# Will this change to a Trainium2 kernel pass its check?

The kernel runs 3 model parts in a row (internvit, dcn, santa) on the 8 cores of one Trainium2 chip. It is written with Tile and Bass and kept as a source tree under src/, which a build step joins into one file. The check builds it, runs it in the instruction-level simulator with the race detector on, and compares the outputs with a reference. The source before the change passes.

## The change

~~~diff
--- a/src/common/norm.py
+++ b/src/common/norm.py
@@ -6,6 +6,17 @@
     for i in range(n):
         ins = k.nc.vector.bn_stats(st[:, i, :], x[:, i * width : (i + 1) * width])
     return f.dve.tick(ins)
+def to_rows(k, f, bank, st, out, ready):
+    n = st.shape[0]
+    f.pe.wait(ready)
+    m = f.pe.tick(k.nc.tensor.transpose(bank[0:12, 0:n], st, k.c.identf[0:n, 0:n]))
+    f.act.wait(m)
+    return f.act.tick(k.nc.scalar.copy(out, bank[0:12, 0:n])), m
+def from_rows(k, f, bank, rows):
+    n = rows.shape[2]
+    for r in range(8):
+        ins = k.nc.tensor.transpose(bank[0:n, 12 * r : 12 * r + 12], rows[:, r, :], k.c.identf[0:12, 0:12])
+    return bank[0:n, 0:96].rearrange("p (r b c) -> p r b c", r=8, b=2), f.pe.tick(ins)
 def aggregate(k, f, mv, parts):
     for out, part in zip(mv, parts, strict=True):
         ins = k.nc.vector.bn_aggr(out, part)
--- a/src/dcn/cross0.py
+++ b/src/dcn/cross0.py
@@ -68,8 +68,7 @@
         z0, z1 = c.cross(const), c.deep(const)
         f.finish(z0, k.stream.slot("c0"))
         f.finish(z1, k.stream.slot("d1"), d.yT)
-        for t, a in ((d.hsA, 96), (d.hsBC, 160), (d.ysT, 192)):
-            f.finish(f.pool.tick(k.nc.gpsimd.memset(t[:, a : a + 12], 0.0)), t)
+        f.finish(f.pool.tick(k.nc.gpsimd.memset(d.hsBC[:, 160:172], 0.0)), d.hsBC)
         f.finish(c.crossed, pp[2], d.bc0, d.pk2, d.cols2)
         f.finish(c.hidden, pp[2], d.cols2)
         for m in out[2:]:
--- a/src/dcn/cross1.py
+++ b/src/dcn/cross1.py
@@ -3,7 +3,7 @@
 from src.dcn.rows import turn_own
 from src.internvit.feed import down
 from src.internvit.mlp import share_b
-from src.common.norm import statistics
+from src.common.norm import statistics, to_rows
 from src.common.pe import accumulate, turn
 from src.common.types import ACT, ALU, LOG_EXP, P
 class Second:
@@ -46,7 +46,7 @@
     def statistics(self):
         k, f, p = self.k, self.f, self.p
         self.taken = statistics(k, f, p.st[0 : p.rows], self.turned, p.blocks, self.rows)
-        f.finish(self.taken, p.hs_tile)
+        f.finish(self.taken, p.st_tile)
     def keep(self):
         k, f, p = self.k, self.f, self.p
         f.act.wait(self.rows, self.taken)
@@ -60,9 +60,14 @@
         a.product()
         a.evacuate()
         down(k, f, m, pp[3], None, range(6, 8))
-        for step in (a.total, a.hidden, a.turn, a.statistics, a.keep):
+        for step in (a.total, a.hidden, a.turn, a.statistics):
             step()
         out, _ = share(k, f, d.parts[1], pp[1:3])
+        f.pe.wait(a.summed)
+        rows, turned = to_rows(k, f, pp[0][:, 1, :], d.stA[0:96, :], d.stTA[0:12, :], a.taken)
+        f.finish(rows, d.stTA, pp[0])
+        f.finish(turned, d.stA)
+        a.keep()
         done = down(k, f, m, pp[3], None, range(8, 12))
         out, shared = share(k, f, d.parts[2], pp[1:3], *out)
         f.finish(done, m.hid, pp[3], k.stream.slot("down1"), k.stream.slot("down2"))
@@ -82,10 +87,9 @@
         turned = turn_own(k, f, m.y0A, m.y0rA, s.every0["A"], pp[1][:, 1, :])
         c.within(f).product()
         c.evacuate()
-        b.within(f).product(*shared)
-        c.turn()
         f.finish(c.crossed, pp[0])
         f.finish(turned, pp[1])
-        f.finish(c.rows, pp[3])
+        for mark in shared:
+            f.finish(mark, pp[3])
     return b, c
 
--- a/src/dcn/finish.py
+++ b/src/dcn/finish.py
@@ -1,10 +1,11 @@
-from src.common.norm import aggregate, inverse_root
+from src.common.norm import aggregate, from_rows, inverse_root, to_rows
 from src.common.pe import accumulate, blocks, turn
 from src.common.types import ALU, BF16, LOG_EXP, P
-def normalize(k, f, d, p):
+def normalize(k, f, d, p, stall, *ready):
     nc, r = k.nc, slice(0, p.rows)
     xp, mv, rs = p.xp[r], p.mv[r], p.rs[r]
-    m = aggregate(k, f, [mv[:, b, :] for b in range(p.blocks)], [p.stall[r, :, b, :] for b in range(p.blocks)])
+    f.dve.wait(*ready)
+    m = aggregate(k, f, [mv[:, b, :] for b in range(p.blocks)], [stall[r, :, b, :] for b in range(p.blocks)])
     root = inverse_root(k, f, rs, mv[:, :, 1], k.c.eps5[r], m)
     f.dve.wait(m)
     for b in range(p.blocks):
@@ -22,7 +23,7 @@
     m = f.dve.tick(k.nc.vector.tensor_copy(every[0 : p.rows, 0], p.y1[0 : p.rows]))
     f.finish(m, every, p.y1)
 def rows(k, f, d, p, banks, every):
-    ready = normalize(k, f, d, p)
+    ready = normalize(k, f, d, p, p.stall)
     for b in range(p.blocks):
         m, z = deep(k, f, d, p, b, banks[b], ready)
     f.finish(m, p.xp, p.hsall_tile, p.mv, p.rs, d.gn, p.y1)
@@ -33,20 +34,22 @@
     nc, pp, p = k.nc, k.arena.pp, d.parts[0]
     with k.flows.section("dcn_tokens") as f:
         bank = [pp[0][:, i, 0:P].bitcast(BF16).rearrange("p (m q) -> p m q", m=2) for i in range(2)]
-        y1T = d.ysT[:].bitcast(BF16)[:, 0:384].rearrange("p (m t) -> p m t", m=2)
-        st3 = d.ysT[:, 192:204].rearrange("p (b c) -> p b c", b=2)
-        ready = normalize(k, f, d, p)
+        stall, s1 = from_rows(k, f, pp[2][:, 0, :], d.stTallA[0:12])
+        ready = normalize(k, f, d, p, stall, s1)
+        f.finish(s1, d.stTallA, k.c.identf)
         made = [deep(k, f, d, p, b, pp[1][:, b, :], ready) for b in range(2)]
         for b, (m, z) in enumerate(made):
             f.pe.wait(m)
             t = f.pe.tick(turn(k, [bank[b][:, i, 0:96] for i in range(2)], blocks(p.y1[0:96, b, :], 2)))
             f.dve.wait(m)
-            sm = f.dve.tick(nc.vector.bn_stats(st3[0:96, b, :], p.y1[0:96, b, :]))
+            sm = f.dve.tick(nc.vector.bn_stats(d.st3[0:96, 6 * b : 6 * b + 6], p.y1[0:96, b, :]))
             f.act.wait(t)
-            ym = f.act.tick(nc.scalar.copy(y1T[:, :, p.block(b)], bank[b][:, :, 0:96]))
-        f.finish(sm, d.ysT)
-        f.finish(ym, d.ysT, pp[0])
-        f.finish(m, pp[1], p.xp, p.hsall_tile, p.mv, p.rs, d.gn, k.c.eps5)
+            ym = f.act.tick(nc.scalar.copy(d.y1T[:, :, p.block(b)], bank[b][:, :, 0:96]))
+        s3, turned = to_rows(k, f, pp[2][:, 1, :], d.st3[0:96, :], d.st3T[0:12, :], sm)
+        f.finish(s3, d.st3T, pp[2])
+        f.finish(turned, d.st3)
+        f.finish(ym, d.y1T, pp[0])
+        f.finish(m, pp[1], p.xp, p.mv, p.rs, d.gn, k.c.eps5)
         f.finish(sm, p.y1)
         f.finish(t, p.y1, k.c.ident)
         f.finish(z, p.hsall_tile, d.bn, d.bd3, k.stream.slot("d23"))
--- a/src/dcn/parts.py
+++ b/src/dcn/parts.py
@@ -10,13 +10,19 @@
         n, tiles = self.n, "A" if name == "A" else "BC"
         total, at, st = (n, 0, 0) if name == "A" else (SHARED[0], 192 * (name == "C"), 12 * (name == "C"))
         cols = slice(at, at + n)
-        for t in ("x1h", "x1all", "d2p", "d2got", "hs", "hsall"):
+        for t in ("x1h", "x1all", "d2p", "d2got"):
             setattr(self, t + "_tile", getattr(d, t + tiles))
         self.yT = d.yT[:, :, :, column : column + per]
         x = slice(2 * at, 2 * at + 2 * n)
         self.x1h = self.x1h_tile[:, x].rearrange("p (m q) -> p m q", m=2)
         self.x1all = self.x1all_tile[:, :, x].rearrange("p r (m q) -> p r m q", m=2)
         self.d2p, self.d2got = self.d2p_tile[:, :, cols], self.d2got_tile[:, :, cols]
+        if name == "A":
+            self.hs_tile, self.hsall_tile, self.st_tile = d.h2A, d.h2allA, d.stA
+            self.h2, self.h2all, self.st = d.h2A, d.h2allA, d.stA[:].rearrange("p (b c) -> p b c", b=2)
+            return
+        self.hs_tile = self.st_tile = d.hsBC
+        self.hsall_tile = d.hsallBC
         st = slice(total // 2 + st, total // 2 + st + 6 * blocks)
         self.st = self.hs_tile[:, st].rearrange("p (b c) -> p b c", b=blocks)
         self.stall = self.hsall_tile[:, :, st].rearrange("p r (b c) -> p r b c", b=blocks)
--- a/src/dcn/plan.py
+++ b/src/dcn/plan.py
@@ -12,7 +12,11 @@
     "gn": ([256], BF16, 69632),
     "bn": ([256], BF16, 70144),
     "bd3": ([256], BF16, 70656),
-    "ysT": ([204], F32, 71168),
+    "y1T": ([2, 192], BF16, 71168),
+    "stA": ([12], F32, 71936),
+    "st3": ([12], F32, 72000),
+    "stTA": ([96], F32, 58880),
+    "st3T": ([96], F32, 65024),
     "pk2": ([128], BF16, 72192),
     "cols2": ([47], F32, 72448),
     **parts("mv", lambda n, b: [b, 2], F32, 77504, 77536, 77632),
@@ -23,12 +27,13 @@
 }
 OVER_UP = {
     "x1allBC": ([8, 640], BF16, 0),
-    "hsallA": ([8, 108], F32, 10240),
+    "h2allA": ([8, 192], BF16, 10240),
     "hsallBC": ([8, 178], F32, 13696),
     "d2gotBC": ([8, 320], BF16, 19392),
     "d2pA": ([8, 192], BF16, 24512),
     "d2pBC": ([8, 320], BF16, 27584),
 }
+OVER_WO = {"stTallA": ([8, 96], F32, 0), "st3all": ([8, 96], F32, 3072)}
 OVER_C0 = {
     **parts("x2", lambda n, b: [2, 8 * n], F32, 0, 1536, 3072),
     "xpA": ([2, 256], F32, 4096),
@@ -36,7 +41,7 @@
 }
 LATER = {
     **parts("y1", lambda n, b: [b, 256], BF16, 40960, 41984, 43008),
-    "hsA": ([108], F32, 43520),
+    "h2A": ([192], BF16, 43520),
     "hsBC": ([178], F32, 43968),
     "xpC": ([1, 256], F32, 63488),
 }
--- a/src/santa/mlp.py
+++ b/src/santa/mlp.py
@@ -3,21 +3,25 @@
 from src.common.pe import turn
 from src.common.types import BF16, P
 from src.santa.down import down
-from src.santa.up import Norm, spread, token_block, up
-def run_up(k, s, b, c):
+from src.santa.up import Norm, spread, statistics, up
+def run_up(k, d, s, b, c):
     pp, nc = k.arena.pp, k.nc
     with k.flows.section("santa_up") as f:
         for p in (b, c):
             p.within(f)
-        norm = Norm(k, f, s, spread(k, f, s, pp[2], b.evacuate), pp[2])
+        ready = statistics(k, f, s, pp[2][:, 1, 256:512], d.st3all)
+        b.product()
+        c.turn()
+        b.evacuate()
+        norm = Norm(k, f, s, spread(k, f, s, pp[2], *ready), pp[2])
         banks = [pp[i // 2][:, i % 2, :].rearrange("p (m q) -> p m q", m=2) for i in range(4)]
         between = {2: [b.turn], 3: [c.statistics, b.statistics], 5: [c.keep, b.keep]}
         between[10] = [lambda: b.total(b.kept), lambda: c.total(c.kept), b.hidden, c.hidden]
         hid, done = up(k, f, s, norm, banks, between)
-        tokens = s.ys[:].bitcast(BF16).rearrange("p r c -> p (r c)")
+        blocks = s.yall[:].rearrange("p r m t -> p (r m) t")
         for i in range(2):
-            m = f.dve.tick(nc.vector.tensor_copy(s.res[:, i, :], tokens[:, bass.ds(k.pid // 2 * 408 + k.pid % 2 * 192 + 1632 * i, 192)]))
-        f.finish(m, s.res, s.ys)
+            m = f.dve.tick(nc.vector.tensor_copy(s.res[:, i : i + 1, :], blocks[:, bass.ds(k.pid + 8 * i, 1), :]))
+        f.finish(m, s.res, s.yall)
         f.finish(norm.last, pp[2], s.mv)
         f.finish(norm.h[15], s.tt, s.rs, k.c.eps5)
         f.finish(hid, pp[0], pp[1], s.hid, k.tail.cols)
@@ -40,11 +44,11 @@
         for n in range(4):
             b, g = n // 2, n % 2
             bank = pp[n // 2][:, n % 2, :].bitcast(BF16)[0:96, :]
-            blocks = [token_block(s, j)[:, 96 * b : 96 * b + 96] for j in range(8 * g, 8 * g + 8)]
+            blocks = [s.yall[:, j // 2, j % 2, 96 * b : 96 * b + 96] for j in range(8 * g, 8 * g + 8)]
             t = f.pe.tick(turn(k, [bank[:, P * i : P * i + P] for i in range(8)], blocks))
             lane, copy = ((f.dve, nc.vector.tensor_copy), (f.act, nc.scalar.copy))[n % 2]
             lane.wait(t)
             m = lane.tick(copy(s.every1["A"][0:96, b, 1024 * g : 1024 * g + 1024], bank))
             f.finish(m, s.every1["A"], pp[0], pp[1])
-        f.finish(t, s.ys, k.c.ident)
+        f.finish(t, s.yall, k.c.ident)
 
--- a/src/santa/plan.py
+++ b/src/santa/plan.py
@@ -8,7 +8,7 @@
     "y2b1": ([128], BF16, 58112),
     "bd": ([256], BF16, 72640),
     "hid": ([8, 192], BF16, 77824),
-    "ys": ([8, 204], F32, 81408),
+    "yall": ([8, 2, 192], BF16, 81920),
 }
 OVER_Y = {"every0A": ([8, 512], BF16, 0)}
 OVER_UP = {
--- a/src/santa/up.py
+++ b/src/santa/up.py
@@ -1,15 +1,17 @@
 from src.santa import config as cfg
-from src.common.norm import aggregate, inverse_root
-from src.common.types import ACT, ALU, BF16, GELU, P
-def token_block(s, j):
-    return s.ys[:].bitcast(BF16)[:, j // 2, 192 * (j % 2) : 192 * (j % 2) + 192]
-def spread(k, f, s, bank, beside):
+from src.common.norm import aggregate, from_rows, inverse_root
+from src.common.types import ACT, ALU, GELU, P
+def statistics(k, f, s, bank, rows):
+    stall, m = from_rows(k, f, bank, rows[0:12])
+    f.finish(m, rows)
+    f.dve.wait(m)
+    m = aggregate(k, f, [s.mv[0:96, b, :] for b in range(2)], [stall[:, :, b, :] for b in range(2)])
+    r = inverse_root(k, f, s.rs[0:96], s.mv[0:96, :, 1], k.c.eps5[0:96], m)
+    k.nc.scalar.preload_act_table_set(GELU)
+    return m, r
+def spread(k, f, s, bank, *ready):
     nc, c = k.nc, k.c
-    m = aggregate(k, f, [s.mv[0:96, b, :] for b in range(2)], [s.ys[0:96, :, 192 + 6 * b : 198 + 6 * b] for b in range(2)])
-    r = inverse_root(k, f, s.rs[0:96], s.mv[0:96, :, 1], c.eps5[0:96], m)
-    nc.scalar.preload_act_table_set(GELU)
-    beside()
-    f.pe.wait(m, r)
+    f.pe.wait(*ready)
     for i in range(2):
         for b in range(2):
             col = s.mv[0:96, b, 0:1] if i == 0 else s.rs[0:96, b : b + 1]
@@ -22,7 +24,7 @@
         k, f, s, nc, n = self.k, self.f, self.s, self.k.nc, len(self.h)
         t = s.tt[:, n % 4, :]
         f.dve.wait(self.spread, self.h[n - 4] if n > 3 else None)
-        m = f.dve.tick(nc.vector.tensor_tensor(t, token_block(s, j), self.rows[:, 0, 0:192], ALU.subtract))
+        m = f.dve.tick(nc.vector.tensor_tensor(t, s.yall[:, j // 2, j % 2, :], self.rows[:, 0, 0:192], ALU.subtract))
         f.dve.wait(m)
         m = self.last = f.dve.tick(nc.vector.tensor_tensor(t, t, self.rows[:, 1, 0:192], ALU.mult))
         f.act.wait(m)
--- a/src/schedule.py
+++ b/src/schedule.py
@@ -10,7 +10,7 @@
 from src.santa import mlp as smlp
 from src.santa.down import reduce
 from src.setup import arrivals, setup
-SEMS = 25
+SEMS = 27
 def run(k):
     v, m, d, s = setup(k)
     pp, tiles = k.arena.pp, arrivals(v, m, d, s)
@@ -40,14 +40,15 @@
     vmlp.total_a(k, m)
     line.gather((d.yT, m.y0A, "R p j q -> S p R j q"))
 def dcn(k, line, m, d, s):
-    gather = lambda n, p: line.gather((getattr(d, n + "all" + p), getattr(d, n + ("h" if n == "x1" else "") + p), "R p c -> S p R c"))
+    gather = lambda out, mine: line.gather((out, mine, "R p c -> S p R c"))
     swap = lambda p: line.swap((getattr(d, "d2got" + p), getattr(d, "d2p" + p), "R p s c -> s p R c"))
     cross0.run(k, d, m)
-    gather("x1", "A"), swap("A")
+    gather(d.x1allA, d.x1hA), swap("A")
     cross1.run_a(k, d, m)
-    gather("hs", "A"), gather("x1", "BC")
+    gather(d.stTallA[0:12], d.stTA[0:12]), gather(d.h2allA, d.h2A), gather(d.x1allBC, d.x1hBC)
     finish.run_a(k, d, s)
-    line.gather((s.ys, d.ysT, "R p c -> S p R c"))
+    gather(d.st3all[0:12], d.st3T[0:12])
+    line.gather((s.yall, d.y1T, "R p m t -> S p R m t"))
     tokens_sent = line.keep_count()
     swap("BC")
     others = cross1.others(k, d, m, s)
@@ -57,8 +58,8 @@
         k.stream.behind_sends(f, "sd3")
     vmlp.total_b(k, m)
     line.to_first(own_rows(s, m, "A"))
-    smlp.run_up(k, s, *others)
-    gather("hs", "BC")
+    smlp.run_up(k, d, s, *others)
+    gather(d.hsallBC, d.hsBC)
 def small_loads(k, f, d, s):
     b_down = k.ins[santa.N + "b_down"]
     weights.load_columns(k, f, d)
--- a/src/setup.py
+++ b/src/setup.py
@@ -7,14 +7,14 @@
 from src.internvit import plan as vplan
 from src.santa import config as santa
 from src.santa import plan as splan
-SLOTS = [*range(19), 0, 12, 9]
+SLOTS = [*range(19), 0, 11, 9]
 def setup(k):
     ins, slots = k.ins, k.stream.sems
     k.sems = SimpleNamespace(x=slots[10:14], own=[slots[14], slots[4]], w=slots[15:18], early=slots[18], late=slots[9], tail=slots[2], rows=slots[3])
     k.stream.plan(vit.loads(ins) + dcn.loads(ins) + santa.loads(ins), SLOTS)
     place, over = k.arena.place, k.arena.over_slots
     v, m, d, s = place("vit", vplan.ENTER), place("mlp", vplan.MLP), place("dcn", dplan.PLACES), place("santa", splan.PLACES)
-    more = [(d, place("dcn2", dplan.LATER)), (d, over("dcn3", dplan.OVER_UP, 2, 4)), (d, over("dcn4", dplan.OVER_C0, 10))]
+    more = [(d, place("dcn2", dplan.LATER)), (d, over("dcn3", dplan.OVER_UP, 2, 4)), (d, over("dcn4", dplan.OVER_C0, 10)), (d, over("dcn5", dplan.OVER_WO, 1))]
     more += [(s, place("santa2", splan.OVER_Y)), (s, over("santa3", splan.OVER_UP, 2, 4))]
     more += [(s, over(f"santa_{n}", places, n)) for n, places in splan.OVER_SLOTS.items()]
     for layer, tensors in more:
@@ -29,6 +29,6 @@
     k.tail = Pack(k, dcn.COLUMNS + santa.COLUMNS, d.pk2, d.cols2)
     return v, m, d, s
 def arrivals(v, m, d, s):
-    parts = [d.yT, *(getattr(d, n + p) for n in ("x1all", "d2got", "hsall") for p in ("A", "BC"))]
-    return [v.srall, v.gotA, v.gotB, m.hA1, m.hB, m.gA, m.gB, *parts, s.ys, *s.every0.values(), *s.every1.values(), s.got0, s.got1, *s.every2a, *s.every2b]
+    parts = [d.yT, *(getattr(d, n + p) for n in ("x1all", "d2got") for p in ("A", "BC")), d.h2allA, d.hsallBC, d.stTallA, d.st3all]
+    return [v.srall, v.gotA, v.gotB, m.hA1, m.hB, m.gA, m.gB, *parts, s.yall, *s.every0.values(), *s.every1.values(), s.got0, s.got1, *s.every2a, *s.every2b]
 
~~~

## Review

The diff moves the finish mark of the statistics in src/dcn/cross1.py from p.hs_tile to p.st_tile and moves a.keep behind the new to_rows call in that file. What do the second-layer class, run_a and others read, write and finish, and which waits stand ahead of each pp bank in these lines?

~~~text
$ cat -n src/dcn/cross1.py | sed -n '1,80p'
1	from src.dcn import config as cfg
2	from src.dcn.cross0 import product, share
3	from src.dcn.rows import turn_own
4	from src.internvit.feed import down
5	from src.internvit.mlp import share_b
6	from src.common.norm import statistics
7	from src.common.pe import accumulate, turn
8	from src.common.types import ACT, ALU, LOG_EXP, P
9	class Second:
10	    def __init__(self, k, d, p, product_bank, sum_bank, rows_bank):
11	        self.k, self.d, self.p = k, d, p
12	        self.z1, self.z2, self.turned = p.two(product_bank), sum_bank[:, 0 : p.n], rows_bank[0 : p.rows, 0 : 256 * p.blocks]
13	    def within(self, f):
14	        self.f = f
15	        return self
16	    def product(self, *free):
17	        k, f, p = self.k, self.f, self.p
18	        f.pe.wait(*free)
19	        self.z = product(k, f, self.z1, k.stream.view("c1"), lambda j: p.x1all[:, j // 2, j % 2, :], 16)
20	        f.finish(self.z, p.x1all_tile, k.stream.slot("c1"))
21	    def evacuate(self):
22	        k, f, p, nc = self.k, self.f, self.p, self.k.nc
23	        f.dve.wait(self.z)
24	        for m in range(2):
25	            t = f.dve.tick(nc.vector.scalar_tensor_tensor(p.x2[:, m, :], self.z1[:, m, :], k.tail.col(cfg.N + "b_c1", m), p.own[:, m, :], ALU.add, ALU.mult))
26	        f.dve.wait(t)
27	        self.read = t
28	        self.crossed = f.dve.tick(nc.vector.tensor_add(p.x2[:], p.x2[:], p.x1[:]))
29	        f.finish(self.crossed, p.x1, p.own, p.x2, self.d.cols2)
30	    def total(self, *free):
31	        k, f, p = self.k, self.f, self.p
32	        f.pe.wait(*free)
33	        self.shares = f.pe.tick(accumulate(k, self.z2, ((k.c.ident[:], p.d2got[:, r, :]) for r in range(8))))
34	        f.finish(self.shares, p.d2got_tile)
35	    def hidden(self):
36	        k, f, p = self.k, self.f, self.p
37	        f.act.wait(self.shares)
38	        self.summed = f.act.tick(k.nc.scalar.activation(p.h2[:], self.z2, ACT.Relu, bias=k.tail.col(cfg.N + "b_d2", 0)))
39	        f.finish(self.summed, p.hs_tile, self.d.cols2)
40	    def turn(self, *free):
41	        k, f, p = self.k, self.f, self.p
42	        f.pe.wait(self.crossed, *free)
43	        out = [self.turned[:, 256 * b + P * m : 256 * b + P * m + P] for b in range(p.blocks) for m in range(2)]
44	        self.rows = f.pe.tick(turn(k, out, [p.x2[:, m, p.block(b)] for b in range(p.blocks) for m in range(2)], exact=True))
45	        f.finish(self.rows, p.x2, k.c.identf)
46	    def statistics(self):
47	        k, f, p = self.k, self.f, self.p
48	        self.taken = statistics(k, f, p.st[0 : p.rows], self.turned, p.blocks, self.rows)
49	        f.finish(self.taken, p.hs_tile)
50	    def keep(self):
51	        k, f, p = self.k, self.f, self.p
52	        f.act.wait(self.rows, self.taken)
53	        self.kept = f.act.tick(k.nc.scalar.copy(p.xp[0 : p.rows].rearrange("p b c -> p (b c)"), self.turned))
54	        f.finish(self.kept, p.xp)
55	def run_a(k, d, m):
56	    pp = k.arena.pp
57	    with k.flows.section("dcn_second_a") as f:
58	        k.nc.scalar.preload_act_table_set(LOG_EXP)
59	        a = Second(k, d, d.parts[0], pp[0][:, 0, :], pp[0][:, 1, :], pp[0][:, 0, :]).within(f)
60	        a.product()
61	        a.evacuate()
62	        down(k, f, m, pp[3], None, range(6, 8))
63	        for step in (a.total, a.hidden, a.turn, a.statistics, a.keep):
64	            step()
65	        out, _ = share(k, f, d.parts[1], pp[1:3])
66	        done = down(k, f, m, pp[3], None, range(8, 12))
67	        out, shared = share(k, f, d.parts[2], pp[1:3], *out)
68	        f.finish(done, m.hid, pp[3], k.stream.slot("down1"), k.stream.slot("down2"))
69	        for o in out[2:]:
70	            f.finish(o, pp[1], pp[2])
71	        for mark in (a.summed, a.kept):
72	            f.finish(mark, pp[0])
73	        f.finish(shared, k.stream.slot("d23"), k.c.ident)
74	def others(k, d, m, s):
75	    pp = k.arena.pp
76	    b = Second(k, d, d.parts[1], *[pp[3][:, 0, :]] * 3)
77	    c = Second(k, d, d.parts[2], pp[0][:, 0, :], *[pp[3][:, 1, :]] * 2)
78	    with k.flows.section("dcn_others") as f:
79	        done = down(k, f, m, pp[3], None, range(12, 16))
80	        f.finish(done, m.hid, k.stream.slot("down3"))
~~~

Line 45 of src/dcn/cross1.py releases identf at the row turn and line 49 releases p.hs_tile at the statistics, while the diff adds a transpose that reads identf. Line 40 has optional waits. Where are finish, tick, wait, section, place, over and over_slots defined, so that the meaning of a release can be read?

~~~text
$ grep -rnE 'def |^class ' src/common
src/common/params.py:2:class Pack:
src/common/params.py:3:    def __init__(self, k, names, raw, cols, colsb=None):
src/common/params.py:9:    def load(self, f, lane, sem):
src/common/params.py:15:    def turn(self, f, loaded, psum, lane):
src/common/params.py:24:    def col(self, name, i=0):
src/common/params.py:27:    def block(self, name, n):
src/common/params.py:29:    def colb(self, name, i=0):
src/common/norm.py:3:def statistics(k, f, st, x, n, *ready):
src/common/norm.py:9:def aggregate(k, f, mv, parts):
src/common/norm.py:13:def inverse_root(k, f, rs, var, eps, ready, scale=1.0):
src/common/norm.py:19:def column_sums(k, f, out, x, ready):
src/common/norm.py:22:def center(k, f, c, x, sums, width, sq, helper, *ready):
src/common/arena.py:13:class Arena:
src/common/arena.py:14:    def __init__(self, nc, stack):
src/common/arena.py:23:    def over_slots(self, layer, places, slot, n=1):
src/common/arena.py:25:    def _at(self, name, free, dtype, offset):
src/common/arena.py:27:    def place(self, layer, places, area=WORK_AT, limit=WORK_BYTES):
src/common/flow.py:4:class Lane:
src/common/flow.py:5:    def __init__(self, eng, sem, section):
src/common/flow.py:7:    def tick(self, ins):
src/common/flow.py:11:    def wait(self, *marks):
src/common/flow.py:16:class Flow:
src/common/flow.py:17:    def __init__(self, done, lanes, section):
src/common/flow.py:21:    def load(self, lane, sem, out, in_):
src/common/flow.py:25:    def finish(self, mark, *tensors):
src/common/flow.py:27:    def end(self, *tensors, lanes=ENGINES):
src/common/flow.py:31:class Flows:
src/common/flow.py:32:    def __init__(self, tc):
src/common/flow.py:39:    def section(self, name):
src/common/stream.py:1:class Stream:
src/common/stream.py:2:    def __init__(self, tc, arena):
src/common/stream.py:7:    def plan(self, loads, slots):
src/common/stream.py:11:    def slot(self, key):
src/common/stream.py:13:    def view(self, key, part=0):
src/common/stream.py:19:    def issue(self, flow, upto, credit=None):
src/common/stream.py:28:    def behind_sends(self, flow, upto):
src/common/stream.py:32:    def ready(self, lane, key):
src/common/consts.py:16:def make(k):
src/common/exchange.py:6:class Group:
src/common/exchange.py:7:    def __init__(self, sem):
(63 lines in all)
~~~

The listing shows Lane, Flow and Flows in src/common/flow.py, Arena in src/common/arena.py and Stream in src/common/stream.py, but no bodies. The question on release rests on src/common/flow.py: does finish record one mark per tensor, and what makes a later section wait for it, identf included?

~~~text
$ cat -n src/common/flow.py | sed -n '1,75p'
1	from contextlib import contextmanager
2	ENGINES = ("pe", "act", "dve", "pool", "sp")
3	SETS = 3
4	class Lane:
5	    def __init__(self, eng, sem, section):
6	        self.eng, self.sem, self.section, self.n, self.seen = eng, sem, section, 0, {}
7	    def tick(self, ins):
8	        ins.then_inc(self.sem, 1)
9	        self.n += 1
10	        return (self.sem, self.n, self.section)
11	    def wait(self, *marks):
12	        for mark in marks:
13	            if mark is not None and mark[2] == self.section and self.seen.get(id(mark[0]), 0) < mark[1]:
14	                self.seen[id(mark[0])] = mark[1]
15	                self.eng.wait_ge(mark[0], mark[1])
16	class Flow:
17	    def __init__(self, done, lanes, section):
18	        self.done, self.lanes, self.section, self.loads = done, lanes, section, {}
19	        for name, lane in lanes.items():
20	            setattr(self, name, lane)
21	    def load(self, lane, sem, out, in_):
22	        lane.eng.dma_start(out=out, in_=in_).then_inc(sem, 16)
23	        self.loads[sem] = self.loads.get(sem, 0) + 16
24	        return (sem, self.loads[sem], self.section)
25	    def finish(self, mark, *tensors):
26	        self.done.setdefault(mark[:2], []).extend(t[:] for t in tensors)
27	    def end(self, *tensors, lanes=ENGINES):
28	        for name in lanes:
29	            if self.lanes[name].n:
30	                self.finish((self.lanes[name].sem, self.lanes[name].n), *tensors)
31	class Flows:
32	    def __init__(self, tc):
33	        nc = tc.nc
34	        self.tc, self.count = tc, 0
35	        self.engines = dict(pe=nc.tensor, act=nc.scalar, dve=nc.vector, pool=nc.gpsimd, sp=nc.sync)
36	        shared = dict(pool=tc.alloc_semaphore("pool"), sp=None)
37	        self.sems = [shared | {e: tc.alloc_semaphore(f"{e}{i}") for e in ENGINES[:3]} for i in range(SETS)]
38	    @contextmanager
39	    def section(self, name):
40	        sems = self.sems[self.count % SETS]
41	        self.count += 1
42	        done = {}
43	        flow = Flow(done, {e: Lane(self.engines[e], sems[e], self.count) for e in ENGINES}, self.count)
44	        with self.tc.tile_critical(name=name, done=done):
45	            yield flow
46	            for lane in flow.lanes.values():
47	                if lane.n:
48	                    done.setdefault((lane.sem, lane.n), [])
49	            for sem, n in flow.loads.items():
50	                done.setdefault((sem, n), [])
~~~

The listing placed Arena at line 13 of src/common/arena.py, without its bodies. The diff adds an overlay on slot 1 and new places in the work area. How do place, over_slots and _at compute an address, what is WORK_BYTES, and does anything there check for overlap?

~~~text
$ cat -n src/common/arena.py | sed -n '1,45p'
1	from types import SimpleNamespace
2	from concourse import mybir
3	from src.common.types import BF16, F32, P
4	SLOTS, SLOT_BYTES = 15, 8192
5	CONST_BYTES = 1536
6	LATE_SLOTS, LATE_AT = 4, 8192
7	RING_AT = 0
8	CONST_AT = RING_AT + SLOTS * SLOT_BYTES
9	WORK_AT = CONST_AT + CONST_BYTES
10	WORK_BYTES = 86 * 1024
11	TOTAL = WORK_AT + WORK_BYTES
12	SIZE = {F32: 4, BF16: 2}
13	class Arena:
14	    def __init__(self, nc, stack):
15	        self.nc = nc
16	        base = -(-nc.sbuf_base // 32) * 32
17	        stack.enter_context(nc.sbuf_tensor("arena", [P, TOTAL + 32], mybir.dt.uint8))
18	        assert base + TOTAL <= nc.sbuf_usable_end
19	        self.base = base
20	        self.ring = [self._at(f"ring{i}", [SLOT_BYTES // 2], BF16, RING_AT + i * SLOT_BYTES) for i in range(SLOTS)]
21	        self.ring += [self._at(f"ring{SLOTS + i}", [SLOT_BYTES // 2], BF16, WORK_AT + LATE_AT + i * SLOT_BYTES) for i in range(LATE_SLOTS)]
22	        self.pp = [nc.alloc_psum_tensor(f"pp{i}", [P, 2, 512], F32) for i in range(4)]
23	    def over_slots(self, layer, places, slot, n=1):
24	        return self.place(layer, places, RING_AT + slot * SLOT_BYTES, n * SLOT_BYTES)
25	    def _at(self, name, free, dtype, offset):
26	        return self.nc.alloc_sbuf_tensor_at(name, [P, *free], dtype, offset=self.base + offset)
27	    def place(self, layer, places, area=WORK_AT, limit=WORK_BYTES):
28	        out = SimpleNamespace()
29	        for name, (free, dtype, offset) in places.items():
30	            size = SIZE[dtype]
31	            for n in free:
32	                size *= n
33	            assert offset % 32 == 0 and offset + size <= limit, (layer, name, offset, size)
34	            setattr(out, name, self._at(f"{layer}_{name}", free, dtype, area + offset))
35	        return out
~~~

src/common/flow.py records tensors under a tick mark and passes them to tile_critical. Line 21 of src/common/arena.py places ring slots 15 to 18 inside the work area from byte 8192 to 40960, and the assert of place in line 33 checks only alignment and limit. From the SEMS and gather hunks: what is the order in lines 1 to 80 of src/schedule.py, and what surrounds the sends?

~~~text
$ cat -n src/schedule.py | sed -n '1,80p'
1	import concourse.bass as bass
2	from src.common import consts
3	from src.common.types import P
4	from src.dcn import cross0, cross1, finish, weights
5	from src.internvit import enter, half_b, ln1, qkv
6	from src.internvit import mlp as vmlp
7	from src.internvit.attend import Attend
8	from src.outputs import store
9	from src.santa import config as santa
10	from src.santa import mlp as smlp
11	from src.santa.down import reduce
12	from src.setup import arrivals, setup
13	SEMS = 25
14	def run(k):
15	    v, m, d, s = setup(k)
16	    pp, tiles = k.arena.pp, arrivals(v, m, d, s)
17	    att = Attend(k, v, (pp[0], pp[3]), [pp[2][:, i, :] for i in range(2)], [pp[1][:, i, :] for i in range(2)])
18	    ln1.padding(k, v)
19	    consts.make(k)
20	    with k.x.line(SEMS, [t[:] for t in tiles]) as line:
21	        internvit(k, line, v, m, d, s, att)
22	        dcn(k, line, m, d, s)
23	        tokens(k, line, m, d, s)
24	def internvit(k, line, v, m, d, s, att):
25	    ln1.statistics(k, v, lambda f, *ready: qkv.prepare(k, f, v, *ready))
26	    line.gather((v.srall[0 : ln1.ROWS], v.sr[0 : ln1.ROWS], "R p c -> S p R c"))
27	    ln1.own_rows(k, v)
28	    enter.run(k, v, att)
29	    enter.to_owners(line, v.mixa, v.gotA)
30	    line.settle()
31	    half_b.run(k, v, m, att)
32	    line.to_sibling(m.hA1[:], m.hA[:])
33	    enter.to_owners(line, v.mixb, v.gotB)
34	    line.settle()
35	    vmlp.first(k, v, m, lambda f: weights.fold(k, f), lambda f: small_loads(k, f, d, s))
36	    line.to_sibling(m.hB[:, 1], m.hB[:, 0])
37	    line.settle()
38	    line.to_sibling(m.gA[:], m.sA[:])
39	    vmlp.second_up(k, m)
40	    vmlp.total_a(k, m)
41	    line.gather((d.yT, m.y0A, "R p j q -> S p R j q"))
42	def dcn(k, line, m, d, s):
43	    gather = lambda n, p: line.gather((getattr(d, n + "all" + p), getattr(d, n + ("h" if n == "x1" else "") + p), "R p c -> S p R c"))
44	    swap = lambda p: line.swap((getattr(d, "d2got" + p), getattr(d, "d2p" + p), "R p s c -> s p R c"))
45	    cross0.run(k, d, m)
46	    gather("x1", "A"), swap("A")
47	    cross1.run_a(k, d, m)
48	    gather("hs", "A"), gather("x1", "BC")
49	    finish.run_a(k, d, s)
50	    line.gather((s.ys, d.ysT, "R p c -> S p R c"))
51	    tokens_sent = line.keep_count()
52	    swap("BC")
53	    others = cross1.others(k, d, m, s)
54	    line.to_sibling(m.gB[:], m.sB[:])
55	    line.settle(tokens_sent)
56	    with k.flows.section("santa_load") as f:
57	        k.stream.behind_sends(f, "sd3")
58	    vmlp.total_b(k, m)
59	    line.to_first(own_rows(s, m, "A"))
60	    smlp.run_up(k, s, *others)
61	    gather("hs", "BC")
62	def small_loads(k, f, d, s):
63	    b_down = k.ins[santa.N + "b_down"]
64	    weights.load_columns(k, f, d)
65	    own = [(s.bd[:, P * i : P * i + P], b_down[bass.ds(k.spid * P + 1024 * i, P)]) for i in range(2)]
66	    f.finish(weights.load_rows(k, f, d, *own), s.bd)
67	def rows(s, p):
68	    every = s.every1[p.name]
69	    return lambda r: every[0 : p.rows, r], p.y1[0 : p.rows], every
70	def own_rows(s, m, half):
71	    every = s.every0[half]
72	    return lambda r: every[:, r], getattr(m, "y0r" + half)[:], every
73	def tokens(k, line, m, d, s):
74	    a, b, c = d.parts
75	    smlp.own_rows(k, s, m)
76	    line.to_first(own_rows(s, m, "B"))
77	    for what in ("0A", "0B"):
78	        store(k, s, what)
79	    smlp.run_down(k, s, 0)
80	    line.swap((s.got0, s.part0, "R p s t -> s p R t"))
~~~

src/common/arena.py checks no overlap between two layers, so offsets decide. Which places, dictionaries and overlays of src/ give tensors a byte offset, so that stTA, st3T and yall can be set against their neighbours?

~~~text
$ grep -rnE '^\s+"\w+": \(\[|\*\*parts\(|^[A-Z_0-9]+ = \{|OVER_\w+ = ' src
src/internvit/plan.py:2:ENTER = {
src/internvit/plan.py:3:    "xnT": ([8, 1024], BF16, 0),
src/internvit/plan.py:5:    "raw": ([4, 512], F32, 16384),
src/internvit/plan.py:6:    "rsb": ([2, 512], F32, 32768),
src/internvit/plan.py:7:    "xl": ([1024], BF16, 36864),
src/internvit/plan.py:8:    "pT": ([4, 512], BF16, 81920),
src/internvit/plan.py:9:    "rc": ([512], F32, 86016),
src/internvit/plan.py:10:    "wraw": ([3, 8, 128], BF16, 38912),
src/internvit/plan.py:11:    "ws": ([3, 8, 128], BF16, 45056),
src/internvit/plan.py:12:    "qa": ([2, 1024], BF16, 51200),
src/internvit/plan.py:13:    "ka": ([2, 1024], BF16, 55296),
src/internvit/plan.py:14:    "va": ([2, 8, 128], BF16, 59392),
src/internvit/plan.py:15:    "srall": ([8, 128], BF16, 63488),
src/internvit/plan.py:16:    "mixa": ([512], BF16, 63488),
src/internvit/plan.py:17:    "mixb": ([512], BF16, 64512),
src/internvit/plan.py:18:    "gotA": ([8, 64], BF16, 65536),
src/internvit/plan.py:19:    "gotB": ([8, 64], BF16, 66560),
src/internvit/plan.py:20:    "xo": ([1024], BF16, 67584),
src/internvit/plan.py:21:    "xb": ([8, 128], F32, 69632),
src/internvit/plan.py:22:    "lift": ([384], BF16, 69632),
src/internvit/plan.py:23:    "head": ([384], BF16, 70400),
src/internvit/plan.py:24:    "tail": ([384], F32, 71168),
src/internvit/plan.py:25:    "sr": ([128], BF16, 72704),
src/internvit/plan.py:26:    "bsel": ([8, 9], BF16, 72960),
src/internvit/plan.py:27:    "rscol": ([8], F32, 73120),
src/internvit/plan.py:28:    "lnv": ([1], F32, 73152),
src/internvit/plan.py:29:    "t9": ([3, 3], BF16, 73184),
src/internvit/plan.py:30:    "pk1": ([128], BF16, 73984),
src/internvit/plan.py:31:    "gain": ([8], F32, 74496),
src/internvit/plan.py:32:    "gb": ([2, 8], BF16, 74592),
src/internvit/plan.py:33:    "cols1": ([64], F32, 74656),
src/internvit/plan.py:34:    "cols1b": ([64], BF16, 74912),
src/internvit/plan.py:35:    "brow": ([3, 128], BF16, 75168),
src/internvit/plan.py:36:    "st6": ([2, 6], F32, 76000),
src/internvit/plan.py:37:    "mr": ([3], F32, 76064),
src/internvit/plan.py:38:    "mneg": ([2, 4, 72], BF16, 76512),
src/internvit/plan.py:39:    "beat": ([1], F32, 76128),
src/internvit/plan.py:41:MLP = {
src/internvit/plan.py:42:    "hA": ([8, 64], BF16, 79872),
src/internvit/plan.py:43:    "hA1": ([8, 64], BF16, 80896),
(131 lines in all)
~~~

The listing stopped in src/internvit/plan.py and did not reach the dcn or santa plans; line 60 of src/schedule.py shows run_up after santa_load and total_b, so b.product now reads x1allBC and slot c1 later. Which loads exist in which order, and which code issues and frees their slots?

~~~text
$ grep -rnE 'def loads|stream\.(slot|issue|behind_sends|plan|sems)|\("(up|wo|wqkv|down|c0|c1|d1|d23|sup|sd)[0-9]*"|"sd|"c1"|"d1"' src
src/main.py:14:    for n in ("c0", "c1", "d1", "d2", "d3"):
src/internvit/config.py:12:def loads(ins):
src/internvit/norm2.py:17:        w = [k.stream.view("wo0"), k.stream.view("wo1")]
src/internvit/mlp.py:9:        k.stream.behind_sends(f, "sd0")
src/internvit/mlp.py:20:                f.finish(o, v.gotB, k.stream.slot("wo0"), k.stream.slot("wo1"))
src/internvit/mlp.py:34:        f.finish(up.done[3], m.hA, m.hA1, *(k.stream.slot(f"up{j}") for j in range(4)))
src/internvit/mlp.py:42:        f.finish(done, m.hid, *(k.stream.slot(f"down{j}") for j in range(4)))
src/internvit/mlp.py:50:        f.finish(down(k, f, m, pp[3], up.out, range(3)), pp[3], k.stream.slot("down0"))
src/internvit/mlp.py:51:        f.finish(up.done[3], m.hB, *(k.stream.slot(f"up{j}") for j in range(4)))
src/internvit/half_b.py:19:        k.stream.behind_sends(f, "d23")
src/internvit/half_b.py:34:        f.finish(a.projected, k.stream.slot("wo0"), k.stream.slot("wo1"))
src/internvit/enter.py:9:        k.stream.issue(f, "c0")
src/internvit/ln1.py:36:        k.stream.issue(f, "up0")
src/schedule.py:57:        k.stream.behind_sends(f, "sd3")
src/dcn/config.py:4:def loads(ins):
src/dcn/config.py:6:    out = [(n, [(rows("w_" + n), (16, 256))]) for n in ("c0", "d1", "c1")]
src/dcn/config.py:7:    return out + [("d23", [(rows("w_d2"), (2, 1024)), (rows("w_d3"), (8, 256))])]
src/dcn/cross0.py:20:        m = product(k, f, self.z[0], k.stream.view("c0"), self.rhs, 8)
src/dcn/cross0.py:32:        m = product(k, f, self.z[1], k.stream.view("d1"), self.rhs, 8)
src/dcn/cross0.py:40:    nc, w, out = k.nc, k.stream.view("d23", 0), []
src/dcn/cross0.py:59:        f.finish(down(k, f, m, pp[3], None, range(3, 6)), m.hid, pp[3], k.stream.slot("down0"), k.stream.slot("down1"))
src/dcn/cross0.py:69:        f.finish(z0, k.stream.slot("c0"))
src/dcn/cross0.py:70:        f.finish(z1, k.stream.slot("d1"), d.yT)
src/dcn/cross0.py:77:        f.finish(shared, k.stream.slot("d23"), k.c.ident)
src/dcn/finish.py:14:    w3, out, r = k.stream.view("d23", 1), bank[0 : p.rows, 0:256], slice(0, p.rows)
src/dcn/finish.py:29:    f.finish(z, p.hsall_tile, d.bn, d.bd3, k.c.ident, k.stream.slot("d23"))
src/dcn/finish.py:52:        f.finish(z, p.hsall_tile, d.bn, d.bd3, k.stream.slot("d23"))
src/dcn/weights.py:5:    for key in ("c0", "d1"):
src/dcn/weights.py:9:        f.finish(m, k.stream.slot(key))
src/dcn/cross1.py:19:        self.z = product(k, f, self.z1, k.stream.view("c1"), lambda j: p.x1all[:, j // 2, j % 2, :], 16)
src/dcn/cross1.py:20:        f.finish(self.z, p.x1all_tile, k.stream.slot("c1"))
src/dcn/cross1.py:68:        f.finish(done, m.hid, pp[3], k.stream.slot("down1"), k.stream.slot("down2"))
src/dcn/cross1.py:73:        f.finish(shared, k.stream.slot("d23"), k.c.ident)
src/dcn/cross1.py:80:        f.finish(done, m.hid, k.stream.slot("down3"))
src/setup.py:12:    ins, slots = k.ins, k.stream.sems
src/setup.py:14:    k.stream.plan(vit.loads(ins) + dcn.loads(ins) + santa.loads(ins), SLOTS)
src/santa/down.py:5:    w = [k.stream.view(f"sd{j}") for j in range(4)]
src/santa/config.py:5:def loads(ins):
src/santa/config.py:8:    return out + [(f"sd{j}", [(rows("w_down")[:, 2 * j : 2 * j + 2, :], (2, 2048))]) for j in range(4)]
src/santa/mlp.py:25:        f.finish(done, s.h, *(k.stream.slot(f"su{j}") for j in range(4)))
(41 lines in all)
~~~

The plan entries of santa are still unprinted, and the SLOTS hunk of the diff moves one load from slot 12 to slot 11. The first listing named src/common/stream.py for Stream. How does the stream pair loads with slots and semaphores, and what does behind_sends wait for?

~~~text
$ cat -n src/common/stream.py | sed -n '1,50p'
1	class Stream:
2	    def __init__(self, tc, arena):
3	        self.arena = arena
4	        self.sems = [tc.alloc_semaphore(f"slot_{i}") for i in range(len(arena.ring))]
5	        self.keys, self.loads, self.slots, self.marks = [], {}, {}, {}
6	        self.next = 0
7	    def plan(self, loads, slots):
8	        for (key, parts), slot in zip(loads, slots, strict=True):
9	            self.keys.append(key)
10	            self.loads[key], self.slots[key] = parts, slot
11	    def slot(self, key):
12	        return self.arena.ring[self.slots[key]]
13	    def view(self, key, part=0):
14	        at = 0
15	        for i, (_, (a, b)) in enumerate(self.loads[key]):
16	            if i == part:
17	                return self.slot(key)[:, at : at + a * b].rearrange("p (a b) -> p a b", a=a)
18	            at += a * b
19	    def issue(self, flow, upto, credit=None):
20	        flow.sp.wait(credit)
21	        last = self.keys.index(upto)
22	        while self.next <= last:
23	            key = self.keys[self.next]
24	            for part, (src, _) in enumerate(self.loads[key]):
25	                self.marks[key] = flow.load(flow.sp, self.sems[self.slots[key]], self.view(key, part), src)
26	            flow.finish(self.marks[key], self.slot(key))
27	            self.next += 1
28	    def behind_sends(self, flow, upto):
29	        m = flow.pool.tick(flow.pool.eng.memset(self.beat[:], 0.0))
30	        flow.finish(m, self.beat)
31	        self.issue(flow, upto, m)
32	    def ready(self, lane, key):
33	        lane.wait(self.marks[key])
~~~

The diff changes src/santa/plan.py to hold yall at byte 81920, and run_up now also runs b.product over x1allBC. Which santa tensors lie over slots 2 to 5, over slot 1 and over the work bytes of the moved dcn tensors?

~~~text
$ cat -n src/santa/plan.py | sed -n '1,60p'
1	from src.common.types import BF16, F32
2	PLACES = {
3	    "part0": ([8, 192], BF16, 51200),
4	    "part1": ([8, 192], BF16, 54272),
5	    "y2a0": ([128], BF16, 57344),
6	    "y2a1": ([128], BF16, 57600),
7	    "y2b0": ([128], BF16, 57856),
8	    "y2b1": ([128], BF16, 58112),
9	    "bd": ([256], BF16, 72640),
10	    "hid": ([8, 192], BF16, 77824),
11	    "ys": ([8, 204], F32, 81408),
12	}
13	OVER_Y = {"every0A": ([8, 512], BF16, 0)}
14	OVER_UP = {
15	    "every1B": ([8, 2, 256], BF16, 0),
16	    "mv": ([2, 2], F32, 10240),
17	    "rs": ([2], F32, 10272),
18	    "res": ([2, 192], BF16, 10304),
19	    "every1C": ([8, 1, 256], BF16, 19392),
20	    "tt": ([4, 192], F32, 24512),
21	}
22	OVER_SLOTS = {
23	    6: {"got0": ([8, 192], BF16, 0), "got1": ([8, 192], BF16, 3072)},
24	    7: {"every0B": ([8, 512], BF16, 0)},
25	    8: {"h": ([16, 192], BF16, 0)},
26	    11: {"every1A": ([2, 2048], BF16, 0)},
27	    1: {f"every2{h}{i}": ([8, 128], BF16, 2048 * (2 * "ab".index(h) + i)) for h in "ab" for i in range(2)},
28	}
~~~

The load lists put sd0 to sd3 last, so the third-last slot is sd1 and the changed entry, slot 11, is likely sd2; line 26 of src/santa/plan.py places every1A over slot 11 as well. In src/santa/mlp.py, does the every1A copy come before or after the sd2 reads, and what runs inside santa_up?

~~~text
$ cat -n src/santa/mlp.py | sed -n '1,60p'
1	import concourse.bass as bass
2	from src.dcn.rows import turn_own
3	from src.common.pe import turn
4	from src.common.types import BF16, P
5	from src.santa.down import down
6	from src.santa.up import Norm, spread, token_block, up
7	def run_up(k, s, b, c):
8	    pp, nc = k.arena.pp, k.nc
9	    with k.flows.section("santa_up") as f:
10	        for p in (b, c):
11	            p.within(f)
12	        norm = Norm(k, f, s, spread(k, f, s, pp[2], b.evacuate), pp[2])
13	        banks = [pp[i // 2][:, i % 2, :].rearrange("p (m q) -> p m q", m=2) for i in range(4)]
14	        between = {2: [b.turn], 3: [c.statistics, b.statistics], 5: [c.keep, b.keep]}
15	        between[10] = [lambda: b.total(b.kept), lambda: c.total(c.kept), b.hidden, c.hidden]
16	        hid, done = up(k, f, s, norm, banks, between)
17	        tokens = s.ys[:].bitcast(BF16).rearrange("p r c -> p (r c)")
18	        for i in range(2):
19	            m = f.dve.tick(nc.vector.tensor_copy(s.res[:, i, :], tokens[:, bass.ds(k.pid // 2 * 408 + k.pid % 2 * 192 + 1632 * i, 192)]))
20	        f.finish(m, s.res, s.ys)
21	        f.finish(norm.last, pp[2], s.mv)
22	        f.finish(norm.h[15], s.tt, s.rs, k.c.eps5)
23	        f.finish(hid, pp[0], pp[1], s.hid, k.tail.cols)
24	        f.finish(c.summed, pp[3])
25	        f.finish(done, s.h, *(k.stream.slot(f"su{j}") for j in range(4)))
26	        f.end(k.c.identf, k.c.ident, lanes=("pe",))
27	def own_rows(k, s, vm):
28	    with k.flows.section("vit_rows") as f:
29	        f.finish(turn_own(k, f, vm.y0B, vm.y0rB, s.every0["B"], k.arena.pp[2][:, 0, :]), k.arena.pp[2])
30	def run_down(k, s, i):
31	    pp = k.arena.pp
32	    with k.flows.section(f"santa_down{i}") as f:
33	        z, out = down(k, f, s, i, [pp[j // 2][:, j % 2, :] for j in range(4)])
34	        for m in out:
35	            f.finish(m, pp[0], pp[1])
36	        f.finish(z, s.hid, *(k.stream.slot(f"sd{j}") for j in range(4)))
37	def token_rows(k, s):
38	    pp, nc = k.arena.pp, k.nc
39	    with k.flows.section("santa_tokens") as f:
40	        for n in range(4):
41	            b, g = n // 2, n % 2
42	            bank = pp[n // 2][:, n % 2, :].bitcast(BF16)[0:96, :]
43	            blocks = [token_block(s, j)[:, 96 * b : 96 * b + 96] for j in range(8 * g, 8 * g + 8)]
44	            t = f.pe.tick(turn(k, [bank[:, P * i : P * i + P] for i in range(8)], blocks))
45	            lane, copy = ((f.dve, nc.vector.tensor_copy), (f.act, nc.scalar.copy))[n % 2]
46	            lane.wait(t)
47	            m = lane.tick(copy(s.every1["A"][0:96, b, 1024 * g : 1024 * g + 1024], bank))
48	            f.finish(m, s.every1["A"], pp[0], pp[1])
49	        f.finish(t, s.ys, k.c.ident)
~~~

Line 47 of src/santa/mlp.py copies into every1A inside token_rows, and line 33 runs the down product; line 36 releases the sd slots. These lines did not show which of token_rows and run_down comes first. What is that order in src/schedule.py, and which work tensors are placed near bytes 58880, 65024 and 81920?

~~~text
$ grep -rnE 'smlp\.(token_rows|run_down)|^    ("\w+": |\*\*parts).*[ (](5[1-9]|6[0-5]|8[0-7])[0-9]{3}[,)]' src
src/internvit/plan.py:8:    "pT": ([4, 512], BF16, 81920),
src/internvit/plan.py:9:    "rc": ([512], F32, 86016),
src/internvit/plan.py:12:    "qa": ([2, 1024], BF16, 51200),
src/internvit/plan.py:13:    "ka": ([2, 1024], BF16, 55296),
src/internvit/plan.py:14:    "va": ([2, 8, 128], BF16, 59392),
src/internvit/plan.py:15:    "srall": ([8, 128], BF16, 63488),
src/internvit/plan.py:16:    "mixa": ([512], BF16, 63488),
src/internvit/plan.py:17:    "mixb": ([512], BF16, 64512),
src/internvit/plan.py:18:    "gotA": ([8, 64], BF16, 65536),
src/internvit/plan.py:43:    "hA1": ([8, 64], BF16, 80896),
src/internvit/plan.py:45:    "xhB": ([8, 64], BF16, 82944),
src/internvit/plan.py:47:    "sqB": ([8, 64], BF16, 84992),
src/internvit/plan.py:49:    "rsB": ([64], F32, 86272),
src/internvit/plan.py:56:    "hid": ([16, 128], BF16, 51200),
src/internvit/plan.py:57:    "y0A": ([8, 64], BF16, 60416),
src/internvit/plan.py:58:    "y0rA": ([512], BF16, 61440),
src/internvit/plan.py:59:    "y0B": ([8, 64], BF16, 60416),
src/internvit/plan.py:60:    "y0rB": ([512], BF16, 59392),
src/internvit/plan.py:65:    "gB": ([8, 64], BF16, 57344),
src/schedule.py:79:    smlp.run_down(k, s, 0)
src/schedule.py:85:    smlp.run_down(k, s, 1)
src/schedule.py:87:    smlp.token_rows(k, s)
src/dcn/plan.py:7:    **parts("own", lambda n, b: [2, 8 * n], BF16, 55296, 56064, 56832),
src/dcn/plan.py:8:    **parts("x1", lambda n, b: [2, 8 * n], F32, 57344, 63488, 62464),
src/dcn/plan.py:9:    "x1hA": ([384], BF16, 65536),
src/dcn/plan.py:22:    "x1allA": ([8, 384], BF16, 81920),
src/dcn/plan.py:41:    "xpC": ([1, 256], F32, 63488),
src/santa/plan.py:3:    "part0": ([8, 192], BF16, 51200),
src/santa/plan.py:4:    "part1": ([8, 192], BF16, 54272),
src/santa/plan.py:5:    "y2a0": ([128], BF16, 57344),
src/santa/plan.py:6:    "y2a1": ([128], BF16, 57600),
src/santa/plan.py:7:    "y2b0": ([128], BF16, 57856),
src/santa/plan.py:8:    "y2b1": ([128], BF16, 58112),
src/santa/plan.py:11:    "ys": ([8, 204], F32, 81408),
~~~

Lines 79, 85 and 87 of src/schedule.py put token_rows after both run_down sections, so every1A over slot 11 follows the sd2 reads. The diff adds two gathers and raises SEMS to 27. In src/common/exchange.py, where the first listing put Group, how are semaphores given to sends, and what orders a remote write behind the receiver's readers?

~~~text
$ cat -n src/common/exchange.py | sed -n '1,80p'
1	from collections import Counter
2	from contextlib import contextmanager
3	from concourse import mybir
4	from concourse.replica_groups import get_cc_xor_peer_info, get_hbm_peer
5	from src.common.types import CORES, GROUPS
6	class Group:
7	    def __init__(self, sem):
8	        self.sem, self.broadcasts, self.single, self.sources = sem, 0, Counter(), []
9	class Line:
10	    def __init__(self, tc, cc):
11	        self.tc, self.cc, self.used = tc, cc, 0
12	        self.keep_count()
13	    def _sem(self):
14	        self.used += 1
15	        return self.cc.sems[self.used - 1]
16	    def keep_count(self):
17	        before, self.sent = getattr(self, "sent", None), Group(self._sem())
18	        return before
19	    def settle(self, group=None):
20	        g = group or self.sent
21	        if g.single:
22	            for arm in self.tc.SwitchCoreId([mybir.EngineType.Pool], n=128):
23	                self.cc.wait_inc(g.sem, g.broadcasts + g.single[arm.logical], acquire_for_writing=g.sources, block_collective=True)
24	        else:
25	            self.cc.wait_inc(g.sem, g.broadcasts, acquire_for_writing=g.sources, block_collective=True)
26	        g.broadcasts, g.single, g.sources = 0, Counter(), []
27	    def _broadcast(self, items, kind):
28	        sem, g, total = self._sem(), self.sent, 0
29	        for out, mine, pattern in items:
30	            g.broadcasts += self.tc.nc.gpsimd.remote_dma_broadcast_local_sem_inc
31	            g.sources.append(mine[:])
32	            total += self.cc.remote_dma_broadcast_einops(out[:], mine[:], remote_sem=sem, local_sem=g.sem, **{kind: pattern})
33	        self.cc.wait_inc(sem, total, acquire=[out[:] for out, _, _ in items])
34	    def _single(self, arm, to, out, mine, sem):
35	        g = self.sent
36	        g.single[arm] += bin(to["dma_engine_mask"]).count("1")
37	        self.cc.remote_dma(out, mine, remote_sem=sem, local_sem=g.sem, **to)
38	    def gather(self, *items):
39	        self._broadcast(items, "repeat")
40	    def swap(self, *items):
41	        self._broadcast(items, "rearrange")
42	    def to_sibling(self, out, mine):
43	        sem = self._sem()
44	        self.sent.sources.append(mine)
45	        for arm in self.tc.SwitchCoreId([mybir.EngineType.Pool], n=128):
46	            peer = get_hbm_peer(arm.pa)
47	            to = dict(pid=peer.peer_pid, routing_id=peer.peer_routing_id, dma_engine_mask=peer.peer_dma_mask)
48	            self._single(arm.logical, to, out, mine, sem)
49	        self.cc.wait_inc(sem, 16, acquire=[out])
50	    def to_first(self, *items):
51	        sem = self._sem()
52	        self.sent.sources += [mine for _, mine, _ in items]
53	        route = lambda core, rank, node: get_cc_xor_peer_info(core, rank, node_id_4=node)
54	        total = sum(bin(route(r, r, 0).peer_dma_mask).count("1") for r in range(1, CORES))
55	        for arm in self.tc.SwitchCoreId([mybir.EngineType.Pool], n=128):
56	            rank = arm.logical % CORES
57	            if rank:
58	                peer = route(arm.logical, rank, arm.node_id_4)
59	                to = dict(pid=peer.peer_pid, routing_id=peer.peer_routing_id, dma_engine_mask=peer.peer_dma_mask)
60	                for slot, mine, _ in items:
61	                    self._single(arm.logical, to, slot(rank), mine, sem)
62	            else:
63	                self.cc.wait_inc(sem, total * len(items), acquire=[every[:] for _, _, every in items])
64	class Exchange:
65	    def __init__(self, k):
66	        self.k = k
67	    @contextmanager
68	    def line(self, n, outs):
69	        with self.k.tc.collective(replica_groups=GROUPS, sems=n, shared_outs=outs) as cc:
70	            yield Line(self.k.tc, cc)
~~~

src/common/exchange.py lines 13 to 15 and 28 give each gather its own semaphore, and lines 33 and 21 to 25 wait for arrivals and release sources at settle; the two added gathers match the two added semaphores. Left open: the unread rest of src/dcn/parts.py after its new early return, and the Tile and collective internals. Does the changed kernel pass the check?

## Verdict

1. The change sends token statistics as transposed rows, splits h2A and y1T from them, and moves b.product and c.turn into santa_up.
2. PSUM: cross1.py lines 12, 33, 38 and 59 put the sum of A in pp[0][:,1], read by hidden. The added transpose waits for a.summed first. a.keep reads the other half, pp[0][:,0].
3. pp[3]: b uses half 0, c half 1 (cross1.py 76-77). b.turn waits for crossed in its section; the totals wait for kept (santa/mlp.py 15). Release of pp[3] across sections rests on Tile, not read.
4. c1 lives past santa_load. The config order makes the changed slot sd2, now slot 11 instead of 12, likely to spare c1. every1A also lies over slot 11, but token_rows (schedule.py 87) follows both run_down sections (79, 85).
5. Bytes: x1A ends at 57344+2*192*4=58880, where stTA starts; stTA ends at 58880+384=59264, before y0rB at 59392. x1B ends at 63488+1536=65024, where st3T starts. yall ends at 81920+6144=88064, the limit; it shares x1allA's bytes, whose product precedes the sent y1T.
6. Each gather takes one semaphore (exchange.py 13-15, 28); two gathers are added, 25+2=27.
7. Open: the early return in parts.py may skip later lines; slot 1 reuse is likely ordered by earlier gathers. The largest risk, c1's longer life, comes out safe.

Forecast: passes.

## The check

~~~text
tile_stack_internvit_dcn_santa.py: 37 modules, 1754 lines
Relative error of output 0 in the simulator: 2.665e-03
Relative error of output 1 in the simulator: 4.486e-03
Relative error of output 2 in the simulator: 5.110e-03
1 passed
~~~

## What the pass rests on

The check passed, so the open points of the verdict did not fire. The sd entries are the last four loads, which gives sd2 slot 11, but the slot of c1 was only inferred. In src/internvit/config.py, from line 12 that the load listing named, how many loads precede c0, d1 and c1?

~~~text
$ cat -n src/internvit/config.py | sed -n '1,30p'
1	N = "internvit_"
2	D, HID = 1024, 2048
3	KB = D // 128
4	POS = 1024
5	HALVES = 2
6	HALF = POS // HALVES
7	HEADS, HEAD = 2, 64
8	OWN = 64
9	EPS = 1e-6
10	SCALE = HEAD**-0.5
11	LATE = [N + n for n in ("ls_a", "b_o", "g_m", "b_m", "b_up", "b_down", "ls_m")]
12	def loads(ins):
13	    rows = lambda n: ins[N + n].rearrange("(k p) c -> p k c", p=128)
14	    out = [(f"wo{j}", [(rows("w_o")[:, 4 * j : 4 * j + 4, :], (4, D))]) for j in range(2)]
15	    out += [(f"up{j}", [(rows("w_up")[:, 4 * (j % 2) : 4 * (j % 2) + 4, D * (j // 2) : D * (j // 2) + D], (4, D))]) for j in range(4)]
16	    out += [(f"down{j}", [(rows("w_down")[:, 4 * j : 4 * j + 4, :], (4, D))]) for j in range(4)]
17	    return out
~~~

The load lists give slots by position, and slot 11 was chosen for sd2 by the diff. Which lines of src/setup.py use SLOTS, and which semaphores are shared with slots 11 and 12?

~~~text
$ grep -rnE 'SLOTS|slots\[|stream\.plan' src/setup.py
10:SLOTS = [*range(19), 0, 11, 9]
13:    k.sems = SimpleNamespace(x=slots[10:14], own=[slots[14], slots[4]], w=slots[15:18], early=slots[18], late=slots[9], tail=slots[2], rows=slots[3])
14:    k.stream.plan(vit.loads(ins) + dcn.loads(ins) + santa.loads(ins), SLOTS)
19:    more += [(s, over(f"santa_{n}", places, n)) for n, places in splan.OVER_SLOTS.items()]
~~~

src/internvit/config.py lines 14 to 16 give 2+4+4=10 loads, so c0, d1 and c1 take slots 10, 11 and 12; src/setup.py line 10 holds SLOTS once, with 11 for sd2. With sd2 put back into slot 12, ahead of b.product in santa_up, how does the check end?

Slot 11 for sd2 keeps the c1 weights in slot 12 alive until b.product reads them in santa_up. With slot 12 again, santa_load (schedule.py lines 56 and 57) loads sd2 over c1 after c.product but before b.product. Both loads use the same ring tensor, so likely no stale-tensor check or race detector objects: Tile orders the load behind c.product and b.product behind the load. b.product should then multiply by sd2's weights, and the rows of part B should come out with wrong values.

~~~diff
--- a/src/setup.py
+++ b/src/setup.py
@@ -7,7 +7,7 @@
 from src.internvit import plan as vplan
 from src.santa import config as santa
 from src.santa import plan as splan
-SLOTS = [*range(19), 0, 11, 9]
+SLOTS = [*range(19), 0, 12, 9]
 def setup(k):
     ins, slots = k.ins, k.stream.sems
     k.sems = SimpleNamespace(x=slots[10:14], own=[slots[14], slots[4]], w=slots[15:18], early=slots[18], late=slots[9], tail=slots[2], rows=slots[3])
~~~

Wrong values are likely: the build and the run should finish without a race or a deadlock, and the comparison with the reference should fail on output 1 or output 2, because b.product would read sd2 in place of c1.

~~~text
tile_stack_internvit_dcn_santa.py: 37 modules, 1754 lines
Relative error of output 0 in the simulator: 2.665e-03
Relative error of output 1 in the simulator: 2.645e-01
Relative error of output 2 in the simulator: 5.110e-03
E   AssertionError: relative error 2.644665e-01 > 2e-2 in output 1
E   assert 0.26446653931905556 < 0.02
1 failed
~~~

## Why

The change moves b.product from the section dcn_others into santa_up, which src/schedule.py runs after santa_load. In src/setup.py, SLOTS now gives sd2 slot 11, where the earlier weights, d1, had their last product in src/dcn/cross0.py, so c1 stays in slot 12 until b.product reads it. The changed kernel passed. With sd2 put back into slot 12 and nothing else altered, output 1 failed with a relative error of 2.645e-01, outputs 0 and 2 kept their errors, and no race or deadlock was reported. The runs do not isolate the wait for a.summed, the byte offsets or the two added gathers. In these runs the kernel held where santa_load put sd2 into a slot whose earlier weights had had their last product, and failed where b.product still had to read them.

Read before the verdict: src/dcn/cross1.py:1-80, src/common/flow.py:1-75, src/common/arena.py:1-45, src/schedule.py:1-80, src/common/stream.py:1-50, src/santa/plan.py:1-60, src/santa/mlp.py:1-60, src/common/exchange.py:1-80.
